# Will this change to a Trainium2 kernel pass its check?

The kernel runs 3 model parts in a row (aimv2, helium, llama1b) on the 8 cores of one Trainium2 chip. It is written with Tile and Bass and kept as a source tree under src/, which a build step joins into one file. The check builds it, runs it in the instruction-level simulator with the race detector on, and compares the outputs with a reference. The source before the change passes.

## The change

~~~diff
--- a/src/aimv2/stages.py
+++ b/src/aimv2/stages.py
@@ -24,6 +24,11 @@
 def output(K):
     with K.section("helium_twice") as (nc, A, L, W, R):
         angles.twice(nc, A, L, W)
+        raw = K.X.handle.sems[0].sem
+        print("RAW", type(raw), raw)
+        for k in range(2, 17, 2):
+            nc.sync.wait_ge(getattr(raw, "sem", raw), k)
+            nc.sync.nop(cycle_cnt=8)
     K.warm(8)
     with K.section("aimv2_output") as (nc, A, L, W, R):
         n = projection.residual(nc, A, L, W, R)
~~~

## Review

The change adds waits on the first semaphore of K.X.handle to nc.sync inside the helium_twice section of src/aimv2/stages.py. What surrounds that section?

~~~text
$ cat -n src/aimv2/stages.py | sed -n '1,60p'
1	from src.aimv2 import close as closing
2	from src.aimv2 import config, front, loads
3	from src.aimv2 import mlp as hidden
4	from src.aimv2 import output as projection
5	from src.common import norms, pe
6	from src.helium import angles, fold
7	from src.helium import loads as h_loads
8	from src.llama1b import cache
9	from src.llama1b import loads as l_loads
10	def attention(K):
11	    with K.section("aimv2_attention") as (nc, A, L, W, R):
12	        nc.scalar.preload_act_table_set(norms.TABLES)
13	        loads.first(nc, A, W, K.ins, K.table)
14	        norms.constants(nc, A, L)
15	        loads.output(nc, A, W, K.ins, (0, 1))
16	        K.pid = nc.sync.partition_id()
17	        loads.second(nc, A, W, K.ins, K.pid)
18	        loads.output(nc, A, W, K.ins, (2, 3))
19	        loads.third(nc, A, W, K.ins, K.table)
20	        h_loads.small(nc, A, W, K.ins)
21	        l_loads.small(nc, A, W, K.ins)
22	        front.run(nc, A, L, W, R)
23	    K.X.move(K.A["a_mixS"][:, :, :], K.A["a_mixT"][:, :], rearrange="R e (S t) -> S e R t", sizes=dict(R=8, S=8, t=64))
24	def output(K):
25	    with K.section("helium_twice") as (nc, A, L, W, R):
26	        angles.twice(nc, A, L, W)
27	    K.warm(8)
28	    with K.section("aimv2_output") as (nc, A, L, W, R):
29	        n = projection.residual(nc, A, L, W, R)
30	        for g in range(2):
31	            s = projection.project(nc, A, L, R, g, n)
32	            if g == 0:
33	                L.pe.hold(nc.sync, A.ready["a_mixS", 0][1])
34	                for name in ("q", "k"):
35	                    h_loads.raw(nc, A, W, K.ins, name)
36	        pe.warm(nc, A, L, 2)
37	        n = projection.factor(nc, A, L, R, A["a_sq"], A["a_rs"][:, :], s, 1024, config.EPS)
38	        for h in range(2):
39	            projection.spread(nc, A, L, h, n)
40	        nc.scalar.preload_act_table_set("silu_and_others")
41	        L.ends(A, pe="a_wo a_mixS a_sq ones consts", act="a_xrT a_x1 a_sq a_rs eps", dve="a_xrT a_x1 a_xg a_g a_rs")
42	    for h in range(2):
43	        K.X.move(K.A[f"a_hmT{h}"][:, :, :, :], K.A[f"a_hm{h}"][:, :, :], repeat="R p k t -> S p R k t")
44	    with K.section("helium_fold_q") as (nc, A, L, W, R):
45	        fold.gains(nc, A, L, W)
46	        fold.chunks(nc, A, L, W, "q", range(8))
47	        L.ends(A, dve="h_g2 h_g")
48	        angles.turn(nc, A, L, R)
49	        pe.warm(nc, A, L, 16)
50	def send(K, h, p):
51	    K.X.move(K.A[f"a_rp{h}{p}"][:, :, :, :], K.A[f"a_yp{h}{p}"][:, :, :, :].rearrange("p s k t -> p (s k t)"),
52	             rearrange="R p (S k t) -> S p R k t", sizes=dict(R=8, S=8, k=4, t=32))
53	def down(K, h, p):
54	    with K.section(f"aimv2_down{h}{p}") as (nc, A, L, W, R):
55	        hidden.down(nc, A, L, R, h, p, 0)
56	        if h == 0:
57	            fold.chunks(nc, A, L, W, "k", range(4 * p, 4 * p + 4))
58	        else:
59	            cache.pairs(nc, A, L, W, "K", p)
60	        L.ends(A, pe=f"a_wd a_hid{h}")
~~~

The section helium_twice at lines 25-26 runs after K.X.move of a_mixT to a_mixS at line 23, and the later section aimv2_output holds nc.sync at line 33 through L.pe, at a count kept in A.ready under a_mixS. Where are X, its handle and move defined in src?

~~~text
$ grep -rnE '\bX\b|handle|\.sems|wait_ge|nop\(' src
src/aimv2/stages.py:23:    K.X.move(K.A["a_mixS"][:, :, :], K.A["a_mixT"][:, :], rearrange="R e (S t) -> S e R t", sizes=dict(R=8, S=8, t=64))
src/aimv2/stages.py:43:        K.X.move(K.A[f"a_hmT{h}"][:, :, :, :], K.A[f"a_hm{h}"][:, :, :], repeat="R p k t -> S p R k t")
src/aimv2/stages.py:51:    K.X.move(K.A[f"a_rp{h}{p}"][:, :, :, :], K.A[f"a_yp{h}{p}"][:, :, :, :].rearrange("p s k t -> p (s k t)"),
src/aimv2/stages.py:86:    K.X.move(K.A["a_uT0"][:, :, :, :], K.A["a_u0"][:, :, :], repeat="R p k t -> S p R k t")
src/aimv2/stages.py:96:    K.X.move(K.A["a_uT1"][:, :, :, :], K.A["a_u1"][:, :, :], repeat="R p k t -> S p R k t")
src/aimv2/stages.py:102:        K.X.move(K.A["h_x20"][:, 0, :], K.A["a_rows0"][16:32, :, :].rearrange("t c n -> t (c n)"), rearrange="R t (S n) -> S (R t) n",
src/aimv2/stages.py:105:        K.X.move(K.A["h_x21"][:, :, :], K.A["a_rows1"][:, :, :].rearrange("t c n -> t (c n)"),
src/aimv2/stages.py:109:    K.X.to_first(y0[:, 2 * h:2 * h + 2, :], lambda r: [(y0[16 * r:16 * r + 16, 2 * h + i, :], rows[16 * i:16 * i + 16, 0, :]) for i in range(2)])
src/common/kit.py:14:        self.X, self.pid = None, None
src/common/kit.py:19:        with self.tc.manual_schedule(engines=ordered), exchange.opened(self.tc, [self.A[n][:] for n in RECEIVED], 24) as self.X:
src/common/lanes.py:11:            engine.wait_ge(self.sem, n)
src/common/exchange.py:7:    def __init__(self, tc, handle):
src/common/exchange.py:8:        self.tc, self.handle, self.used = tc, handle, 0
src/common/exchange.py:11:        return self.handle.sems[self.used - 1]
src/common/exchange.py:14:        inc = self.handle.remote_dma_broadcast_einops(out, src, remote_sem=sem, **pattern)
src/common/exchange.py:15:        self.handle.wait_inc(sem, inc, acquire=[out])
src/common/exchange.py:22:                self.handle.remote_dma(dst, src, remote_sem=sem, pid=to.peer_pid, routing_id=to.peer_routing_id,
src/common/exchange.py:25:                self.handle.wait_inc(sem, total, acquire=[out])
src/common/exchange.py:30:    with tc.collective(replica_groups=GROUPS, shared_outs=outs, sems=count) as handle:
src/common/exchange.py:31:        yield Exchange(tc, handle)
src/common/softmax.py:4:X = mybir.AxisListType.X
src/common/softmax.py:7:    m = L.dve.up(nc.vector.tensor_reduce(out=stat[:, 0:1], in_=s, axis=X, op=ALU.max, negate=True))
src/llama1b/stages.py:46:    K.X.to_first(K.A["l_rp"][:, :], lambda r: [(K.A["l_rp"][16 * r:16 * r + 16, :], K.A["l_yp"][:, :])])
src/llama1b/project.py:6:X = mybir.AxisListType.X
src/llama1b/project.py:12:    L.dve.up(nc.vector.tensor_reduce(out=A["l_s16"][:, :], in_=A["l_sq"][:, :, :].rearrange("p j b -> p b j"), axis=X, op=ALU.add))
src/llama1b/scores.py:6:X = mybir.AxisListType.X
src/llama1b/scores.py:19:    n = L.dve.up(nc.vector.tensor_reduce(out=st[:, 0:1], in_=s, axis=X, op=ALU.max))
src/helium/stages.py:24:        K.X.move(K.A["h_scoutA"][:, :, :, :], K.A["h_scout"][:, :, :], repeat="R p h t -> S p R h t")
src/helium/stages.py:28:    K.X.move(K.A[f"h_mixA{i}"][:, :, :, :], K.A[f"h_mix{i}"][:, :, :], repeat="R p h t -> S p R h t")
src/helium/stages.py:34:    K.X.move(K.A["h_x3A"][:, :, :, :], K.A["h_x3"][:, :, :], repeat="R p n t -> S p R n t")
src/helium/stages.py:39:    K.X.to_first(y1[:, :, :], lambda r: [(y1[:, r, :], K.A[f"h_y1{i}"][:, :])])
src/helium/attend.py:5:X = mybir.AxisListType.X
src/helium/attend.py:21:        m = L.dve.up(nc.vector.tensor_reduce(out=st[:, 0, h:h + 1], in_=s, axis=X, op=ALU.max, negate=True))
~~~

The definitions are at src/common/exchange.py lines 7-31 and src/common/kit.py lines 14-19. How does move pick its semaphore?

~~~text
$ cat -n src/common/exchange.py | sed -n '1,40p'
1	from contextlib import contextmanager
2	from concourse.mybir import EngineType as E
3	from concourse.replica_groups import get_cc_xor_peer_info
4	GROUPS = [list(range(8))]
5	NODE = 128
6	class Exchange:
7	    def __init__(self, tc, handle):
8	        self.tc, self.handle, self.used = tc, handle, 0
9	    def slot(self):
10	        self.used += 1
11	        return self.handle.sems[self.used - 1]
12	    def move(self, out, src, **pattern):
13	        sem = self.slot()
14	        inc = self.handle.remote_dma_broadcast_einops(out, src, remote_sem=sem, **pattern)
15	        self.handle.wait_inc(sem, inc, acquire=[out])
16	    def to_first(self, out, pairs):
17	        sem, total = self.slot(), sum(bin(peer(r, r).peer_dma_mask).count("1") * len(pairs(r)) for r in range(8))
18	        for arm in self.tc.SwitchCoreId([E.Pool], n=NODE):
19	            rank = arm.logical % 8
20	            to = peer(arm.logical, rank)
21	            for dst, src in pairs(rank):
22	                self.handle.remote_dma(dst, src, remote_sem=sem, pid=to.peer_pid, routing_id=to.peer_routing_id,
23	                                       dma_engine_mask=to.peer_dma_mask)
24	            if rank == 0:
25	                self.handle.wait_inc(sem, total, acquire=[out])
26	def peer(core, distance):
27	    return get_cc_xor_peer_info(core, distance)
28	@contextmanager
29	def opened(tc, outs, count):
30	    with tc.collective(replica_groups=GROUPS, shared_outs=outs, sems=count) as handle:
31	        yield Exchange(tc, handle)
~~~

The grep named src/common/kit.py line 19 as the opener of the exchange with a count of 24. How are section, warm, the manual schedule and the semaphore of the exchange set up there?

~~~text
$ cat -n src/common/kit.py | sed -n '1,70p'
1	from contextlib import contextmanager
2	from concourse.mybir import EngineType as E
3	from src.common import arena, consts, exchange, lanes, pe, ring, stream
4	RECEIVED = ("a_mixS", "a_hmT0", "a_hmT1", "a_rp00", "a_rp01", "a_rp10", "a_rp11", "a_uT0", "a_uT1", "a_y0A", "h_x20", "h_x21", "h_scoutA", "h_x3A",
5	            "h_mixA0", "h_mixA1", "h_mixA2", "h_y1A0", "h_y1A1", "h_y1A2", "l_rp")
6	class Kit:
7	    def __init__(self, tc, ins, tables):
8	        self.tc, self.nc, self.ins = tc, tc.nc, ins
9	        self.A = arena.Arena(self.nc)
10	        self.A.plan(*tables)
11	        self.table = self.nc.inline_tensor(consts.table(), "consts")
12	        self.L = lanes.Lanes(tc, 12)
13	        self.W, self.R = stream.Stream(self.nc, self.A, self.L), ring.Ring(self.A, range(7))
14	        self.X, self.pid = None, None
15	    @contextmanager
16	    def exchanges(self):
17	        ordered = {E.PE, E.Activation, E.DVE, E.Pool}
18	        self.nc.gpsimd.memset(self.A["l_rp"][:, :], 0.0)
19	        with self.tc.manual_schedule(engines=ordered), exchange.opened(self.tc, [self.A[n][:] for n in RECEIVED], 24) as self.X:
20	            yield
21	    def warm(self, count):
22	        with self.section("warm") as (nc, A, L, W, R):
23	            pe.warm(nc, A, L, count)
24	    @contextmanager
25	    def section(self, name):
26	        with self.L.section(name):
27	            self.W.open()
28	            self.R.open()
29	            self.A.ready.clear()
30	            yield self.nc, self.A, self.L, self.W, self.R
~~~

Lines 9-15 of exchange.py give each move its own handle semaphore, so index 0 belongs to the first slot taken. Kit.exchanges lists PE, Activation, DVE and Pool as ordered, and SP is not in that set. Where do the tile stubs declare wait_inc and the collective context?

~~~text
$ grep -rnE 'TileCollectiveContext|CollectiveSem|wait_inc|[Mm]onotonic|def wait_ge|def collective' lib/concourse/tile_rust.pyi
(library or docs, not printed)
~~~

The grep over src named src/common/lanes.py line 11 as the one other wait_ge in src. How does Lanes.section open a section, and which engines and semaphores does it list?

~~~text
$ cat -n src/common/lanes.py | sed -n '1,80p'
1	from contextlib import contextmanager
2	class Lane:
3	    def __init__(self, home, name):
4	        self.home, self.sem, self.n, self.seen = home, home.tc.alloc_semaphore(name), 0, {}
5	    def up(self, ins, by=1):
6	        ins.then_inc(self.sem, by)
7	        self.n += by
8	        return self.n
9	    def hold(self, engine, n):
10	        if n > self.seen.get(engine.engine, 0):
11	            engine.wait_ge(self.sem, n)
12	            self.seen[engine.engine] = n
13	    def last(self, *tensors):
14	        self.home.done.setdefault((self.sem, self.n), []).extend(t[:] for t in tensors)
15	class Lanes:
16	    def __init__(self, tc, loads):
17	        self.tc, self.done = tc, None
18	        self.pe, self.act, self.dve, self.pool = (Lane(self, n) for n in ("pe", "act", "dve", "pool"))
19	        self.loads = [Lane(self, f"load{i}") for i in range(loads)]
20	    def ends(self, A, **names):
21	        for lane, text in names.items():
22	            getattr(self, lane).last(*(A[name] for name in text.split()))
23	    @contextmanager
24	    def section(self, name):
25	        lanes = [self.pe, self.act, self.dve, self.pool, *self.loads]
26	        for lane in lanes:
27	            lane.n, lane.seen = 0, {}
28	        self.done = {}
29	        with self.tc.tile_critical(name=name, done=self.done):
30	            yield
31	            for lane in lanes:
32	                if lane.n:
33	                    self.done.setdefault((lane.sem, lane.n), [])
34	        self.done = None
~~~

Lines 24-33 of lanes.py open each section with tile_critical and done over the lane semaphores; the exchange semaphore is not listed. Hazards: a deadlock of SP, a semaphore race on partial counts, a refusal. What does CollectiveSemaphoreHandle carry?

~~~text
$ grep -rnE CollectiveSemaphoreHandle lib/concourse
(library or docs, not printed)
~~~

The grep pointed to bass_primitives_rust.pyi line 48 for the class and tile.py lines 685-908 for its use. Does the class have a sem attribute, and what is its type?

~~~text
$ cat -n lib/concourse/bass_primitives_rust.pyi | sed -n '10,75p'
(library or docs, not printed)
~~~

The class has a property sem of type SemaphoreHandle; that type declares name and num and no sem, so the getattr falls back to the raw handle. What does wait_inc do with a semaphore?

~~~text
$ cat -n lib/concourse/tile.py | sed -n '683,762p'
(library or docs, not printed)
~~~

tile.py lines 745-746 say that the marker of wait_inc executes nothing by default; by line 754 a wait for a kept semaphore always executes. Which docs pages tell of waits on a partial count?

~~~text
$ grep -rnE '[Rr]ace detector|detect_race|racy|several (cores|increments|senders)|intermediate (value|count)|partial (count|value)|different increments' docs
(library or docs, not printed)
~~~

05-dma-engines.md line 152 says this of the count up to 16 of a single DMA, whose engines finish independently: a value below 16 does not tell which bytes landed. It does not speak of sends from several cores. Deadlock turns on the total: the waits ask for 16 at most. The grep for the handle class pointed to tile.py lines 957-1068 for the transfer verbs. What does the einops broadcast there return?

~~~text
$ cat -n lib/concourse/tile.py | sed -n '950,1012p'
(library or docs, not printed)
~~~

The verb returns trigger.ins.remote_sem_inc(), a value of the instruction, at line 1009. The total is the value of remote_sem_inc, so the waits up to 16 pass only if it is at least 16. The order of stages is still open. Which lines of src call attention and output?

~~~text
$ grep -rnE 'exchanges\(|stages|\.attention\b|\.output\(|attention\(K|[a-z]\.(scout|qk|mix)\(K' src
src/aimv2/stages.py:10:def attention(K):
src/aimv2/stages.py:15:        loads.output(nc, A, W, K.ins, (0, 1))
src/aimv2/stages.py:18:        loads.output(nc, A, W, K.ins, (2, 3))
src/aimv2/stages.py:69:                h_loads.output(nc, A, W, K.ins)
src/schedule.py:2:from src.aimv2 import stages as aimv2
src/schedule.py:5:from src.helium import stages as helium
src/schedule.py:7:from src.llama1b import stages as llama
src/schedule.py:10:    with K.exchanges():
src/schedule.py:11:        aimv2.attention(K)
src/schedule.py:13:        aimv2.output(K)
src/schedule.py:26:        helium.mix(K, 0)
src/schedule.py:30:        helium.scout(K)
src/schedule.py:41:        helium.mix(K, 1)
src/schedule.py:43:        llama.mix(K)
src/schedule.py:44:        helium.mix(K, 2)
src/schedule.py:45:        llama.output(K)
src/schedule.py:47:            helium.output(K, i)
src/common/kit.py:16:    def exchanges(self):
src/llama1b/stages.py:29:        loads.output(nc, A, W, K.ins)
~~~

schedule.py calls attention at line 11 and output at line 13; lines of src/schedule.py between them were not read, so an exchange in line 12 is not excluded. The detector's rule and the total of the broadcast stay unread. Does the changed kernel report a semaphore race at the partial waits on SP?

## Verdict

1. The change makes nc.sync wait in helium_twice for 2, 4, up to 16 on the semaphore of handle.sems[0]. bass_primitives_rust.pyi lines 48-50 give that slot a sem property of type SemaphoreHandle, which declares no sem of its own (lines 40-45), so the getattr falls back to raw and raises no error.
2. Before, exchange.py lines 12-15 gave each move one semaphore, and wait_inc asked for the complete total. tile.py lines 952-1009 return that total, and lines 745-746 say that the marker executes nothing by default (line 754 excepts kept semaphores). lanes.py line 11 held the one wait_ge in src.
3. Now SP waits at values below 16. The cores that send a_mixT are ordered by nothing that was read, so a wait for 2 can be met by increments of different senders. lanes.py lines 25-33 do not list this semaphore.
4. Deadlock: the move at stages.py line 23 is written ahead of the section, and Pool is in manual order (kit.py lines 17-19). The total was not read; one smaller than 16 would hang. This stays open, as does line 12 of schedule.py.
5. Refusal: no line read refuses a raw wait on such a semaphore; open, weighed low.
6. Memory: the added waits and nops name no tile.
7. The detector's rule was not read. The partial waits weigh most: a semaphore race is likely.

Forecast: semaphore race.

## The check

~~~text
tile_stack_aimv2_helium_llama1b.py: 43 modules, 1383 lines
E   concourse.bass_interp.WorkerRaceCondition: Worker process crashed during simulation: 1 (exit code 1), 2 (exit code 1), 3 (exit code 1), 5 (exit code 1), 6 (exit code 1), 7 (exit code 1), 8 (exit code 1)
E   Worker 1 raised bass_rust.SemaphoreRace: SP (I-692) waits for semaphore $117 collective_0_88 >= 2, which can be met by core 1 (I-681) (incremented it to 2) and also by core 0 (I-681) (incremented it to 6): on hardware the wait may pass after either.
E   (The other workers' errors are in this exception's `raised`, and on stderr.)
1 failed
~~~

## Finding the cause

The run gave a SemaphoreRace: SP's wait for 2 on semaphore collective_0_88 can be met by core 1 or by core 0. Whether another exchange stands between the a_mixT move and the section is still open; what stands at line 12 of schedule.py, between attention and output?

~~~text
$ cat -n src/schedule.py | sed -n '1,55p'
1	from src.aimv2 import config as a_config
2	from src.aimv2 import stages as aimv2
3	from src.common import consts, kit
4	from src.helium import config as h_config
5	from src.helium import stages as helium
6	from src.llama1b import config as l_config
7	from src.llama1b import stages as llama
8	def run(tc, ins, outs):
9	    K = kit.Kit(tc, ins, (consts.TENSORS, a_config.TENSORS, h_config.TENSORS, l_config.TENSORS))
10	    with K.exchanges():
11	        aimv2.attention(K)
12	        llama.constants(K)
13	        aimv2.output(K)
14	        aimv2.first_up(K)
15	        aimv2.down(K, 0, 0)
16	        aimv2.down(K, 0, 1)
17	        aimv2.second_up(K)
18	        aimv2.down(K, 1, 0)
19	        aimv2.down(K, 1, 1)
20	        helium.project(K, 0)
21	        helium.turn(K, 0)
22	        aimv2.close(K)
23	        helium.weights(K, 0)
24	        llama.keys(K, range(0, 4))
25	        aimv2.rows(K, 0)
26	        helium.mix(K, 0)
27	        llama.merge(K)
28	        llama.keys(K, range(4, 8))
29	        aimv2.rows(K, 1)
30	        helium.scout(K)
31	        helium.send(K, 0)
32	        helium.project(K, 1)
33	        llama.gain(K)
34	        helium.turn(K, 1)
35	        aimv2.result(K, 0)
36	        aimv2.result(K, 1)
37	        llama.project(K)
38	        helium.weights(K, 1)
39	        helium.weights(K, 2)
40	        llama.weights(K)
41	        helium.mix(K, 1)
42	        llama.values(K)
43	        llama.mix(K)
44	        helium.mix(K, 2)
45	        llama.output(K)
46	        for i in range(3):
47	            helium.output(K, i)
48	        llama.total(K)
49	        results(K, outs)
50	def results(K, outs):
51	    nc, A = K.nc, K.A
52	    with K.tc.If(K.pid == 0):
53	        nc.sync.dma_start(out=outs[0][:, :].rearrange("(i p) n -> p i n", p=128), in_=A["a_y0A"][:, :, :])
54	        for i in range(3):
55	            nc.sync.dma_start(out=outs[1][i * 128:(i + 1) * 128, :], in_=A[f"h_y1A{i}"][:, :, :].rearrange("p r n -> p (r n)"))
~~~

The message gives increments to 2 and to 6 but no total. Does the check's output hold the increments of the other workers?

~~~text
$ grep -rnE 'RAW|SemaphoreRace|incremented it|waits for semaphore' check.log
30:bass_rust.SemaphoreRace: SP (I-692) waits for semaphore $117 collective_0_88 >= 2, which can be met by core 1 (I-681) (incremented it to 2) and also by core 7 (I-681) (incremented it to 6): on hardware the wait may pass after either.
44:bass_rust.SemaphoreRace: SP (I-692) waits for semaphore $117 collective_0_88 >= 2, which can be met by core 1 (I-681) (incremented it to 2) and also by core 0 (I-681) (incremented it to 6): on hardware the wait may pass after either.
58:bass_rust.SemaphoreRace: SP (I-692) waits for semaphore $117 collective_0_88 >= 2, which can be met by core 1 (I-681) (incremented it to 2) and also by core 4 (I-681) (incremented it to 6): on hardware the wait may pass after either.
74:bass_rust.SemaphoreRace: core 1 (I-681) increments semaphore 117:collective_0_88 from 2 to 4 and is ordered neither after SP (I-692)'s wait for it >= 2 nor after core 5 (I-681) (incremented it to 2), which that wait counted: on hardware it may land first and be what that wait saw instead.
90:bass_rust.SemaphoreRace: core 5 (I-681) increments semaphore 117:collective_0_88 from 2 to 4 and is ordered neither after SP (I-692)'s wait for it >= 2 nor after core 1 (I-681) (incremented it to 2), which that wait counted: on hardware it may land first and be what that wait saw instead.
104:bass_rust.SemaphoreRace: SP (I-692) waits for semaphore $117 collective_0_88 >= 2, which can be met by core 1 (I-681) (incremented it to 2) and also by core 2 (I-681) (incremented it to 12): on hardware the wait may pass after either.
118:bass_rust.SemaphoreRace: SP (I-692) waits for semaphore $117 collective_0_88 >= 2, which can be met by core 1 (I-681) (incremented it to 2) and also by core 6 (I-681) (incremented it to 12): on hardware the wait may pass after either.
133:E   Worker 1 raised bass_rust.SemaphoreRace: SP (I-692) waits for semaphore $117 collective_0_88 >= 2, which can be met by core 1 (I-681) (incremented it to 2) and also by core 0 (I-681) (incremented it to 6): on hardware the wait may pass after either.
~~~

The broadcast returns remote_sem_inc of its trigger, at tile.py line 1009. On which instruction class does it stand?

~~~text
$ cat -n lib/concourse/mybir.pyi | sed -n '1135,1196p'
(library or docs, not printed)
~~~

Line 12 calls llama.constants, and the earlier grep shows K.X in src/llama1b/stages.py at line 46 alone; lines 30 to 118 of check.log give different cores for the wait for 2. mybir.pyi line 1175 puts remote_sem_inc on the broadcast trigger. Does one wait at that value remove the SemaphoreRace?

The message names SP (I-692), semaphore 117 collective_0_88 and the wait for 2. The move at src/aimv2/stages.py line 23 makes each core send through I-681, and the senders raise the receiver's semaphore in an order that nothing fixes: check.log line 30 gives core 1 at 2 and core 7 at 6, and line 74 gives core 1 against core 5 for the same wait. The added loop range(2, 17, 2) starts below the complete count, so its first wait can be met by either sender. The count that includes all the senders is the return value of the broadcast, remote_sem_inc of its trigger (tile.py lines 1008-1009), which exchange.py lines 14-15 pass to wait_inc.

~~~diff
--- a/src/aimv2/stages.py
+++ b/src/aimv2/stages.py
@@ -26,9 +26,8 @@
         angles.twice(nc, A, L, W)
         raw = K.X.handle.sems[0].sem
         print("RAW", type(raw), raw)
-        for k in range(2, 17, 2):
-            nc.sync.wait_ge(getattr(raw, "sem", raw), k)
-            nc.sync.nop(cycle_cnt=8)
+        nc.sync.wait_ge(getattr(raw, "sem", raw), K.X.handle.last_trigger.ins.remote_sem_inc())
+        nc.sync.nop(cycle_cnt=8)
     K.warm(8)
     with K.section("aimv2_output") as (nc, A, L, W, R):
         n = projection.residual(nc, A, L, W, R)
~~~

The build likely accepts the patch, and the wait on SP then counts the increments of all the senders of a_mixT, so the SemaphoreRace likely disappears and the check passes. The remaining risk is a deadlock, or a clear of the semaphore that is not ordered after the wait on SP.

~~~text
tile_stack_aimv2_helium_llama1b.py: 43 modules, 1382 lines
Relative error of output 0 in the simulator: 3.955e-03
Relative error of output 1 in the simulator: 6.542e-03
Relative error of output 2 in the simulator: 7.873e-03
1 passed
~~~

## Why

The change makes SP wait in helium_twice (src/aimv2/stages.py) for 2, then higher values up to 16, on collective_0_88, the semaphore that the move of a_mixT into a_mixS raises. The changed kernel stopped with SemaphoreRace: the wait for 2 can be met by core 1 (incremented it to 2) and also by core 0 (incremented it to 6). With one wait for the trigger's remote_sem_inc() in place of all eight, the check passed. The messages name only the wait for 2, so the runs do not test the values from 4 to 14 singly.

In these runs, SP's wait for 2 on a semaphore that several cores raise failed, while the count that Exchange.move passes to wait_inc held, announced in the source before the change and also awaited by SP in the version that passed.

Read before the verdict: src/aimv2/stages.py:1-60, src/common/exchange.py:1-40, src/common/kit.py:1-70, src/common/lanes.py:1-80, lib/concourse/bass_primitives_rust.pyi:10-75, lib/concourse/tile.py:683-762, lib/concourse/tile.py:950-1012.
